# Will this change to a Trainium2 kernel pass its check?

The kernel runs 3 model parts in a row (falcon, hunyuan, whisper) on the 8 cores of one Trainium2 chip. It is written with Tile and Bass and kept as a source tree under src/, which a build step joins into one file. The check builds it, runs it in the instruction-level simulator with the race detector on, and compares the outputs with a reference. The source before the change passes.

## The change

~~~diff
--- a/src/common/arena.py
+++ b/src/common/arena.py
@@ -11,6 +11,7 @@
         return f"{name}_{self.serial}"
     def tile(self, name, shape, dtype, offset):
         assert offset + bytes_of(shape, dtype) <= END, (name, shape, offset)
+        print("TILE", self._name(name), shape, offset, bytes_of(shape, dtype))
         return self.sbuf.tile(list(shape), dtype, name=self._name(name), offset=offset)
     def bank(self, name, shape, dtype, bank):
         return self.psum.tile(list(shape), dtype, name=self._name(name), offset=BANK * bank)
--- a/src/common/layout.py
+++ b/src/common/layout.py
@@ -48,12 +48,13 @@
     xot=(1, 2), mxt=(3,), acc=(0, 1, 2),
     cacc=(0, 1), cs=(3, 4, 7, 3, 0, 1, 4, 7), css=(2,), ctp=(5,), cpv=(6,), m2t=(2,), coacc=(0, 1, 7),
     mean=(3,), var=(4,), gps=(5, 6, 5), bps=(7,), xps=(6, 7),
-    up=(0, 1, 2, 3, 4, 5), dn=(0, 1, 2, 3, 4, 5), sum=(0,),
+    up=(0, 1, 2, 3, 4, 5), dn=(0, 1, 2, 3, 4, 0, 1, 2, 3, 4, 0, 1, 2, 3, 4, 2, 3, 4),
 )
 WHISPER = dict(memT=R1, w_up=R0, w_down=R0 + 12800, w_coO=R0 + 25600, w_coC=R0 + 28160)
 WHISPER_EARLY = EARLY + [(R4 + 9280, R4 + 17856), (R1 + 25344, R3)]
-WHISPER_KEPT = [(R3, E2), (R1 + 15360, R1 + 16896), (R5, R5 + 11072), (R1 + 16896, R1 + 25344), (R0 + 29440, R5),
-                (R4, R4 + 9280), (R4 + 17856, R0), (R2, R2 + 16896), (R2 + 19712, R1)]
+WHISPER_BESIDE = [(R3, E2), (R1 + 15360, R1 + 16896), (R5, R5 + 11072), (R4 + 17856, R0), (R0 + 31744, R5)]
+WHISPER_BEHIND = [(R1 + 16896, R1 + 25344), (R0 + 29440, R0 + 31744), (R4, R4 + 9280), (R2, R2 + 16896), (R2 + 19712, R1)]
+WHISPER_KEPT = WHISPER_BESIDE + WHISPER_BEHIND
 WHISPER_BANKS = dict(
     lnA=(5,), hT=(7, 5), b_qkv=(2,), xres=(3,), qk=(6,), v=(7,),
     qkT=(5,), qkcT=(7,), s=(6, 5, 7), sPT=(6,), smix=(5,),
@@ -82,6 +83,9 @@
     ffn = _of(HUNYUAN, w_up=16896, part=8448, w_down=16896, gate=5632, hid=9216, t4=6336, xb=2112, u3=4608,
               recv=33792, cAll=16896, rall=3072, x2tok=2112)
     _apart("whisper's first weights beside hunyuan's ffn", ffn + HUNYUAN_KEPT + WHISPER_EARLY)
+    down = _of(HUNYUAN, part=8448, w_down=16896, hid=9216, t4=6336, recv=33792, x2tok=2112)
+    down += _of(WHISPER, memT=15360)
+    _apart("whisper's first stages beside hunyuan's down projection", down + HUNYUAN_KEPT + WHISPER_EARLY + WHISPER_BESIDE)
     late = _of(WHISPER, memT=15360, w_up=12800, w_down=12800, w_coO=2560, w_coC=1280)
     outg = (HUNYUAN["outg"], HUNYUAN["outg"] + 2816)
     _apart("whisper's x beside its own tiles", late + WHISPER_KEPT + WHISPER_EARLY + [outg])
--- a/src/hunyuan/ffn.py
+++ b/src/hunyuan/ffn.py
@@ -1,7 +1,8 @@
 from src.common.base import ALU, AXX, BF, ENG, F32, block
 from src.common.evacuate import ACT, copy, gelu, hi_lo
 from src.common.ordering import scoped
-from src.common.tensor import accumulate, chain
+from src.common.tensor import accumulate
+from src.common.topology import arms
 from src.hunyuan.config import D, HALF, HT, KT, NT, SL
 def alloc_ffn(k):
     k.hid = k.at("hid", [128, HT, NT, 128], BF)
@@ -38,7 +39,8 @@
     for kt in range(KT):
         for ht in range(HT):
             up_matmul(k, ups[ht], 0, ht, [kt])
-    meanwhile()
+        if kt in meanwhile:
+            meanwhile[kt]()
     for ht in range(HT):
         up_finish(k, ups[ht], 0, ht)
 @scoped
@@ -46,38 +48,45 @@
     up = k.bank("up", [128, 8, HALF], F32)
     up_matmul(k, up, 1, ht)
     up_finish(k, up, 1, ht)
-@scoped
-def down_matmul(k, tt):
-    nc = k.nc
-    part = k.part.next()
-    for c0, c1 in ((0, 512), (512, 1024), (1024, D)):
-        d = k.bank("dn", [128, 512], F32)
-        k.wdn.moving(nc, d[:, 0:c1 - c0], lambda ht: k.hid[:, ht, tt, :], slice(c0, c1))
-        copy(nc, ACT, part[:, c0:c1], d[:, 0:c1 - c0])
-    k.exchange.broadcast(k.recv[tt][:], part[:], alone=tt == NT - 1, rearrange="R p (S n) -> S p R n", sizes={"n": SL})
-@scoped
-def down_finish(k, tt, on_pe=False):
-    nc = k.nc
-    r, o = k.recv[tt], k.o.next()
-    if not on_pe:
-        t4 = k.t4.next()
-        nc.vector.tensor_tensor(t4[:], r[:, 0:4, :], r[:, 4:8, :], ALU.add)
-        nc.vector.tensor_tensor(t4[:, 0:2, :], t4[:, 0:2, :], t4[:, 2:4, :], ALU.add)
-        nc.vector.tensor_tensor(t4[:, 0, :], t4[:, 0, :], t4[:, 1, :], ALU.add)
-        total, t = t4[:, 0, :], t4[:, 1, :]
-    else:
-        ps, t = k.bank("sum", [128, SL], F32), k.t4.next()[:, 0, :]
-        chain(nc, ps[:], [(k.ident[:], r[:, i, :]) for i in range(8)])
-        total = ps[:]
-    nc.vector.tensor_tensor(t, total, k.gsl[:], ALU.mult)
-    nc.vector.tensor_tensor(o[:], t, k.x2tok[:, tt, :], ALU.add)
-    gather_rows(k, tt, o)
-def gather_rows(k, tt, o):
-    rows = k.outg[tt]
-    store = lambda: rows.store(k.nc.sync, k.out[block(tt), :])
-    if tt == 0:
-        rows.share(k.exchange, o[:])
-        store()
-    else:
-        rows.to_rank0(k.exchange, o[:], own=True, then=store, engines=(ENG.Pool, ENG.SP))
+class Down:
+    def __init__(self, k):
+        self.k, self.parts = k, {}
+        self.units = {f"D{tt}{c}": (lambda tt=tt, c=c: self.chunk(tt, c)) for tt in range(NT) for c in range(3)}
+    def chunk(self, tt, c):
+        k, nc = self.k, self.k.nc
+        if c == 0:
+            self.parts[tt] = k.part.next()
+        part, cols = self.parts[tt], slice(512 * c, min(512 * c + 512, D))
+        d = k.bank("dn", [128, 512], F32)[:, 0:cols.stop - cols.start]
+        k.wdn.moving(nc, d, lambda ht: k.hid[:, ht, tt, :], cols)
+        def out():
+            copy(nc, ACT, part[:, cols], d)
+            if cols.stop == D:
+                k.exchange.broadcast(k.recv[tt][:], part[:], rearrange="R p (S n) -> S p R n", sizes={"n": SL})
+        return out
+    def tile(self, tt):
+        with self.k.nc.named_scope(f"down_tile{tt}"):
+            for c in range(3):
+                self.chunk(tt, c)()
+    def finish(self, tt):
+        k, nc = self.k, self.k.nc
+        with nc.named_scope(f"down_finish{tt}"):
+            r, o, t4 = k.recv[tt], k.o.next(), k.t4.next()
+            nc.vector.tensor_tensor(t4[:], r[:, 0:4, :], r[:, 4:8, :], ALU.add)
+            nc.vector.tensor_tensor(t4[:, 0:2, :], t4[:, 0:2, :], t4[:, 2:4, :], ALU.add)
+            nc.vector.tensor_tensor(t4[:, 0, :], t4[:, 0, :], t4[:, 1, :], ALU.add)
+            nc.vector.tensor_tensor(t4[:, 1, :], t4[:, 0, :], k.gsl[:], ALU.mult)
+            nc.vector.tensor_tensor(o[:], t4[:, 1, :], k.x2tok[:, tt, :], ALU.add)
+            if tt == 0:
+                k.outg[tt].share(k.exchange, o[:])
+                k.outg[tt].store(nc.sync, k.out[block(tt), :])
+            else:
+                k.outg[tt].to_rank0(k.exchange, o[:], own=True)
+    def store(self, *tts):
+        k = self.k
+        with k.nc.named_scope("down_store"):
+            for _, rank in arms(k.tc, ENG.SP):
+                if rank == 0:
+                    for tt in tts:
+                        k.outg[tt].store(k.nc.sync, k.out[block(tt), :])
 
--- a/src/hunyuan/plan.py
+++ b/src/hunyuan/plan.py
@@ -10,7 +10,7 @@
     alloc_cross, co_part, cq_group, cq_norm, cross_scores, cross_turn, cross_values, plan_text, text_gain, text_kv,
     text_norm, text_share, text_turn, turn_mix2,
 )
-from src.hunyuan.ffn import alloc_ffn, down_finish, down_matmul, prepare_up, up_first, up_second
+from src.hunyuan.ffn import alloc_ffn, prepare_up, up_first, up_second
 from src.hunyuan.mod import mod_finish, mod_matvec, plan_wmod, silu_cond
 from src.hunyuan.norm2 import centre, deviation, gate_rows, own_gate, residual_rows, split_gate
 from src.hunyuan.oproj import load_own_rows, o_group, residual_base, square, turn_mix
@@ -150,7 +150,7 @@
     co_part(k, accs, 8, KT)
     mod_finish(k, k.m345[:, :, 2 * KT:3 * KT], k.modT[:, 3 * KT:4 * KT], k.vecT[:, 3 * KT:4 * KT])
     split_gate(k)
-def ffn(k, load_next):
+def ffn_up(k, load_next):
     nc = k.nc
     centre(k)
     for g in (0, 4, 8):
@@ -168,17 +168,11 @@
     prepare_up(k, 0, KT)
     own_gate(k)
     load_next()
-    up_first(k, lambda: residual_rows(k))
+    up_first(k, {4: lambda: residual_rows(k)})
+    for ht in range(HT):
+        up_second(k, ht)
+def down_tiles(k):
     k.recv = [k.at("recv", [128, 8, SL], BF, plus=2816 * i) for i in range(NT)]
     k.outg = [Rows(k.at("outg", [128, 8, SL], BF, plus=2816 * i)) for i in range(NT)]
-    k.exchange.open(Block([*k.recv, *k.outg], 12))
-    for ht in range(HT):
-        up_second(k, ht)
-    for tt in range(NT):
-        if tt >= 2:
-            down_finish(k, tt - 2)
-        down_matmul(k, tt)
-    warm_pe(k, 11, 7)
-    down_finish(k, 4)
-    down_finish(k, 5, on_pe=True)
+    return [*k.recv, *k.outg]
 
--- a/src/schedule.py
+++ b/src/schedule.py
@@ -1,7 +1,9 @@
+from src.common.exchange import Block
 from src.falcon import plan as falcon
 from src.falcon.context import Falcon
 from src.hunyuan import plan as hunyuan
 from src.hunyuan.context import Hunyuan
+from src.hunyuan.ffn import Down
 from src.whisper import plan as whisper
 from src.whisper.context import Whisper
 from src.whisper.loads import load_first as load_whisper
@@ -13,10 +15,13 @@
     hunyuan.to_self_attention(h)
     hunyuan.to_x1(h)
     hunyuan.to_x2(h)
-    hunyuan.ffn(h, load_next=lambda: load_whisper(w))
+    hunyuan.ffn_up(h, load_next=lambda: load_whisper(w))
+    tiles = [*hunyuan.down_tiles(h), *whisper.receive_tiles(w)]
+    program.exchange.open(Block(tiles, 12 + 20))
     whisper.take_rows(w, h.outg[0])
     whisper.start(w)
-    whisper.to_x1(w)
-    whisper.to_cross_mix(w)
+    down = Down(h)
+    whisper.to_x1(w, down)
+    whisper.to_cross_mix(w, down)
     whisper.to_output(w)
 
--- a/src/whisper/background.py
+++ b/src/whisper/background.py
@@ -5,7 +5,7 @@
 from src.whisper.config import HF, NF, NK
 from src.whisper.vectors import vector_units
 def background(k):
-    clash = lambda pending, name: pending[:1] == "T" and name[0] != "T" and pending[1] == name[1]
+    clash = lambda pending, name: pending[:1] == "T" and name[0] not in "TD" and pending[1] == name[1]
     return Background(k.stream, kv_units(k), clash, lambda: k.last)
 def kv_units(k):
     nc = k.nc
--- a/src/whisper/loads.py
+++ b/src/whisper/loads.py
@@ -22,10 +22,11 @@
     w_o = [Load(k.w_oO, [(k.w_oO[:, 0::2], wo[0:128]), (k.w_oO[:, 1::2], wo[192:320])])]
     w_o += [Load(k.w_oC, [(k.w_oC[:].rearrange("p q c -> p (q c)"), mid)])]
     w_qkv = [w.load(0) for w in k.w_qkv]
-    plan = [vectors(k), w_qkv, mem(0) + k.w_ck.loads(), mem(1, 2), w_o + mem(3)]
-    plan += [mem(4, 5) + k.w_cq.loads(), k.w_cv.loads()]
+    k.rest = [mem(3, 4), w_o + mem(5), k.w_cq.loads() + k.w_cv.loads()]
     k.first += [load.tile[:] for load in [*w_qkv, *k.w_ck.loads(), *k.w_cq.loads(), *k.w_cv.loads()]]
-    k.stream.section("whisper", plan)
+    k.stream.section("whisper", [vectors(k), w_qkv, mem(0) + k.w_ck.loads(), mem(1, 2)])
+def load_rest(k):
+    k.stream.section("whisper_rest", k.rest)
 def vectors(k):
     rows = [
         ("rowsA", D, ("g_a", "b_a")), ("rowsB", D, ("g_c", "b_c", "g_m", "b_m")),
--- a/src/whisper/plan.py
+++ b/src/whisper/plan.py
@@ -1,5 +1,4 @@
 from src.common.base import BF, F32, NC
-from src.common.exchange import Block
 from src.common.handover import Rows
 from src.whisper.background import background, swap_k, swap_v
 from src.whisper.config import CW, D, HF, NF, NK, T, TC
@@ -8,7 +7,7 @@
     co_projection, cross_mix, cross_norm, cross_out, cross_q, cross_q_tiles, cross_qc_tile, cross_scores,
     cross_softmax, cross_spread, cross_transpose, fold_cq, gather_cmix, spread_cq, swap_cq,
 )
-from src.whisper.loads import late_weights
+from src.whisper.loads import late_weights, load_rest
 from src.whisper.mlp import exchange_partials, final_residual, fold_up, gather_output, mlp, reduce_columns
 from src.whisper.project import o_projection, residual, residual_columns
 from src.whisper.self_attn import (
@@ -18,7 +17,7 @@
 from src.whisper.vectors import constants, feature_columns, late_constants, more_constants, qkv_bias, row_tables
 def take_rows(k, rows):
     k.x = rows.view(D, tokens=slice(0, T))
-def start(k):
+def receive_tiles(k):
     k.qkc_in = k.keep("qkc_in", [T, 2, 32], BF)
     k.cqc = k.keep("cqc", [T, 64], BF)
     k.MO = k.keep("MO", [128, NC, T], BF)
@@ -39,26 +38,36 @@
     shared = [
         k.qkc_in, k.cqc, k.MO, k.MC, k.X1, k.kx, k.kcr, k.vr, k.vo, k.CO, k.CM, k.X2, k.ST1, k.ST2, k.Y3, k.OUT,
     ]
+    k.first += [t[:] for t in shared if t is not k.OUT]
+    return shared
+def start(k):
     k.nc.scalar.preload_act_table_set("natural_log_exp_and_others")
     core_registers(k)
     constants(k)
-    k.exchange.open(Block(shared, 20))
-    k.first += [t[:] for t in shared if t is not k.OUT]
-def to_x1(k):
+def to_x1(k, down):
     k.bg = background(k)
+    k.bg.units.update(down.units)
     run, warm = k.bg.run, lambda n, bank=4: keep_warm(k, n, bank)
-    ln1_normalize(k)
+    down.tile(0)
+    down.tile(1)
     k.lnA, out = feature_columns(k, k.rowsA, "lnA", "lnA", F32)
     out()
-    warm(5)
+    qkv_bias(k)
+    down.finish(0)
+    load_rest(k)
+    down.tile(2)
+    down.finish(1)
+    more_constants(k)
+    down.tile(3)
+    ln1_normalize(k)
+    run("D40 D41")
     ln1_transpose(k)
-    warm(4)
-    qkv_bias(k)
+    run("D42")
     out = residual_columns(k)
     project_qkv(k, 0)
     project_qkv(k, 1)
     out()
-    more_constants(k)
+    down.finish(2)
     evacuate_qk(k)
     swap_c(k)
     project_qkv(k, 2)
@@ -67,36 +76,38 @@
     self_scores(k, 0)
     self_scores(k, 1)
     evacuate_v(k)
-    run("k_bias K00a K01a")
-    warm(2, 0)
+    run("k_bias K00a K01a D50")
     self_softmax(k, 0)
     self_softmax(k, 1)
     self_mix_transpose(k, (0, 1))
-    warm(1, 0)
     self_mix(k, (0, 1))
     gather_mixO(k)
-    run("K00b")
+    run("K00b D51")
     self_transposes_c(k)
     run("T10")
     self_scores(k, 2)
-    run("T11")
+    run("T11 D52")
     self_softmax(k, 2)
     run("K01b T20")
     self_mix_transpose(k, (2,))
-    warm(1)
     self_mix(k, (2,))
     gather_mixC(k)
     row_tables(k)
     late_constants(k)
     run("K10 K11 T21")
+    down.finish(3)
+    down.store(1, 2, 3)
     run("M0 own K20")
     k.res1 = residual(k, k.xb, 4, 0, "res1")
     o_projection(k, lambda: run("K21 T30"), lambda: run("T31"))
-def to_cross_mix(k):
+def to_cross_mix(k, down):
     bg, run, warm = k.bg, k.bg.run, lambda n, bank: keep_warm(k, n, bank)
     run("norms K30")
+    down.finish(4)
     run("T40 K31")
     fold_cq(k)
+    down.finish(5)
+    down.store(4, 5)
     bg.loads += late_weights(k)
     run("T41 M2")
     spread_cq(k)
~~~

## Review

The change moves whisper's receive tiles and first stages beside hunyuan's down projection. It alters bank lists and byte checks in src/common/layout.py. Where do the hunyuan and whisper tiles lie in SBUF and PSUM, and which extents does the file compare?

~~~text
$ cat -n src/common/layout.py | sed -n '1,80p'
1	KB = 1024
2	END = 207 * KB + 512
3	SHARED = (209920, END)
4	FALCON = dict(
5	    w_up0=0, w_up1=16 * KB,
6	    x_late=0,
7	    h_in=16 * KB,
8	    w_o=32 * KB,
9	    mix_in=48 * KB,
10	    outbuf=32 * KB,
11	    own=76 * KB,
12	    h2=64 * KB,
13	    x2=80 * KB,
14	    mix_src=88 * KB,
15	    x=92 * KB, xn=100 * KB, h=108 * KB, w_qkv=124 * KB, v=148 * KB, ka=153 * KB, qa=161 * KB, pt=169 * KB,
16	    mix=181 * KB, junk=182 * KB,
17	    w_up2=92 * KB, w_up3=108 * KB, w_down1=124 * KB, w_down2=140 * KB, recv=156 * KB, part=168 * KB,
18	    rest=181 * KB,
19	)
20	FALCON_KEPT = [(189 * KB, SHARED[0])]
21	FALCON_BANKS = dict(acc=(0, 1), s0=(2,), s1=(3,), st=(4,), pv=(6, 7))
22	R4 = 0
23	R0 = R4 + 24640
24	R5 = R0 + 32768
25	E1 = R5 + 13824
26	R2 = E1 + 21440
27	R1 = R2 + 34144
28	R3 = R1 + 30976
29	E2 = R3 + 16896
30	E3 = E2 + 23904
31	HUNYUAN = dict(
32	    wmod01=R2, bm01r=R2 + 11264, wqkv=R2 + 16896, bqkvr=R2 + 28512, cond=R2 + 29568, hrows=R2 + 29920,
33	    hT=R2, xh=R3, wmod2=R3 + 11264,
34	    w_o=R1, w_cq=R0, w_co=R2, qT=R4, kT=R4 + 3072, V=R4 + 6144, pt=R4 + 8288, mix=R4 + 22112,
35	    memx=R5, memT=R5 + 4096, wckv=R5 + 8192,
36	    wmod345=R0, p=R4, cpt=R4 + 4096, mix2=R4 + 7168, mix2T=R4 + 9984, q2=R4 + 12096, x2b=R4 + 13632, csq=R4 + 15744,
37	    qc=R5, cT=R5 + 3072, x2rows=R5 + 5184, rall=R5 + 8000, x2tok=R5 + 11072, cAll=R3,
38	    w_up=R1, part=R1 + 16896, w_down=R0, gate=R0 + 16896, hid=R0 + 22528,
39	    t4=R4, o=R4 + 5632, xb=R4 + 7168, u3=R4 + 17856, recv=R2, outg=R2 + 16896,
40	)
41	EARLY = [(E1, R2), (E2, E3)]
42	HUNYUAN_KEPT = [(E3, SHARED[0])]
43	HUNYUAN_BANKS = dict(
44	    condT=(5,), modps=(6, 7, 3), b01ps=(5,), bqkvps=(6,), turnh=(7,), turnv=(6,),
45	    tp=(0, 1, 2), qk=(3, 4), vv=(5, 6), tq=(7,),
46	    se=(0, 1, 2, 3, 4, 5, 0, 1, 2, 0, 1, 5), s=(0, 1), st=(2, 4), row=(7,), pv=(6,),
47	    ttp=(0, 1), kv=(4, 5), tkn=(6,),
48	    xot=(1, 2), mxt=(3,), acc=(0, 1, 2),
49	    cacc=(0, 1), cs=(3, 4, 7, 3, 0, 1, 4, 7), css=(2,), ctp=(5,), cpv=(6,), m2t=(2,), coacc=(0, 1, 7),
50	    mean=(3,), var=(4,), gps=(5, 6, 5), bps=(7,), xps=(6, 7),
51	    up=(0, 1, 2, 3, 4, 5), dn=(0, 1, 2, 3, 4, 5), sum=(0,),
52	)
53	WHISPER = dict(memT=R1, w_up=R0, w_down=R0 + 12800, w_coO=R0 + 25600, w_coC=R0 + 28160)
54	WHISPER_EARLY = EARLY + [(R4 + 9280, R4 + 17856), (R1 + 25344, R3)]
55	WHISPER_KEPT = [(R3, E2), (R1 + 15360, R1 + 16896), (R5, R5 + 11072), (R1 + 16896, R1 + 25344), (R0 + 29440, R5),
56	                (R4, R4 + 9280), (R4 + 17856, R0), (R2, R2 + 16896), (R2 + 19712, R1)]
57	WHISPER_BANKS = dict(
58	    lnA=(5,), hT=(7, 5), b_qkv=(2,), xres=(3,), qk=(6,), v=(7,),
59	    qkT=(5,), qkcT=(7,), s=(6, 5, 7), sPT=(6,), smix=(5,),
60	    memT=(0, 1), kv=(2, 3, 4), kv_late=(6, 7),
61	    x=(5, 6), gram=(7,),
62	    cqrows=(0,), cqgb=(5,), cq=(7,), cqT=(7,), cqcT=(5,),
63	    cs=(0, 3), PT=(0, 3, 1, 4), norm=(0,), co=(2,), coc=(5,),
64	    upgb=(4,), x2t=(7,), up=(0, 1, 2, 3, 4), dn=(7, 5, 0), ln3=(6,), red=(4,),
65	)
66	def _apart(what, spans):
67	    spans = sorted(spans)
68	    for (_, end), (start, _) in zip(spans, spans[1:]):
69	        assert end <= start, (what, end, start)
70	def _of(places, **sizes):
71	    return [(places[key], places[key] + size) for key, size in sizes.items()]
72	def check():
73	    for kept in (FALCON_KEPT, HUNYUAN_KEPT + EARLY, WHISPER_KEPT + WHISPER_EARLY):
74	        _apart("spans of a layer", kept + [SHARED])
75	    down = _of(FALCON, w_up0=32 * KB, outbuf=32 * KB, h2=12 * KB, own=3 * KB, x2=8 * KB, w_down1=32 * KB,
76	               recv=24 * KB, rest=8 * KB)
77	    first = _of(HUNYUAN, wmod01=11264, bm01r=5632, wqkv=11616, bqkvr=1056, cond=352, hrows=192)
78	    _apart("hunyuan's first weights beside falcon's down phase", down + FALCON_KEPT + first)
79	    x = [(FALCON["outbuf"], FALCON["outbuf"] + 24 * KB)]
80	    norm = _of(HUNYUAN, hT=16896, xh=11264, wmod2=5632, w_o=30976, memx=13824, qT=8288)
~~~

The lines shown gave the places: recv at R2, outg at R2 + 16896, dn and whisper banks. Memory placement is decided where tiles get allocated. How do keep, at and bank in src/common/arena.py place a tile?

~~~text
$ cat -n src/common/arena.py | sed -n '1,61p'
1	from src.common.base import bytes_of
2	from src.common.layout import END
3	BANK = 2048
4	class Arena:
5	    def __init__(self, tc, stack):
6	        self.sbuf = stack.enter_context(tc.sbuf_pool(name="arena", bufs=1))
7	        self.psum = stack.enter_context(tc.psum_pool(name="banks", bufs=1))
8	        self.serial = 0
9	    def _name(self, name):
10	        self.serial += 1
11	        return f"{name}_{self.serial}"
12	    def tile(self, name, shape, dtype, offset):
13	        assert offset + bytes_of(shape, dtype) <= END, (name, shape, offset)
14	        return self.sbuf.tile(list(shape), dtype, name=self._name(name), offset=offset)
15	    def bank(self, name, shape, dtype, bank):
16	        return self.psum.tile(list(shape), dtype, name=self._name(name), offset=BANK * bank)
17	class Frame:
18	    def __init__(self, arena, spans):
19	        self.arena, self.spans = arena, [list(span) for span in spans]
20	    def take(self, size):
21	        for span in self.spans:
22	            if span[0] + size <= span[1]:
23	                span[0] += size
24	                return span[0] - size
25	        raise MemoryError(f"{size} bytes, left: {self.spans}")
26	    def tile(self, name, shape, dtype):
27	        return self.arena.tile(name, shape, dtype, self.take(bytes_of(shape, dtype)))
28	class Ring:
29	    def __init__(self, arena, name, shape, dtype, offset=0, n=1, banks=None):
30	        self.arena, self.name, self.shape, self.dtype = arena, name, shape, dtype
31	        self.offset, self.banks, self.turn = offset, banks, 0
32	        self.n = n if banks is None else len(banks)
33	    def next(self):
34	        k, self.turn = self.turn % self.n, self.turn + 1
35	        if self.banks is not None:
36	            return self.arena.bank(self.name, self.shape, self.dtype, self.banks[k])
37	        return self.arena.tile(self.name, self.shape, self.dtype, self.offset + k * bytes_of(self.shape, self.dtype))
38	class Memory:
39	    def __init__(self, arena, places, kept, banks, **frames):
40	        self.arena, self.places, self.banks = arena, places, banks
41	        self.kept = Frame(arena, kept)
42	        self.frames = {name: Frame(arena, spans) for name, spans in frames.items()}
43	        self.taken = dict.fromkeys(banks, 0)
44	    def at(self, key, shape, dtype, name=None, plus=0):
45	        return self.arena.tile(name or key, shape, dtype, self.places[key] + plus)
46	    def keep(self, name, shape, dtype, frame=None):
47	        return self.frame(frame).tile(name, shape, dtype)
48	    def frame(self, name):
49	        return self.kept if name is None else self.frames[name]
50	    def ring(self, key, shape, dtype, n=1, frame=None):
51	        if key in self.banks:
52	            return Ring(self.arena, key, shape, dtype, banks=self.banks[key])
53	        if key in self.places:
54	            return Ring(self.arena, key, shape, dtype, self.places[key], n)
55	        return Ring(self.arena, key, shape, dtype, self.frame(frame).take(n * bytes_of(shape, dtype)), n)
56	    def bank(self, key, shape, dtype, at=None, name=None):
57	        if at is None:
58	            banks = self.banks[key]
59	            at = banks[self.taken[key] % len(banks)]
60	            self.taken[key] += 1
61	        return self.arena.bank(name or key, shape, dtype, at)
~~~

In the arena lines SBUF tiles come from the pool arena and PSUM tiles from the pool banks, both at an offset, and frames take the first span that fits. The change also gives Down units to the background planner. Where is class Background defined?

~~~text
$ grep -rnE 'class |Background|\.first\b|k\.ahead|def ahead|tile_critical|tile_release|\.last\b' src
src/hunyuan/context.py:5:class Hunyuan(Context):
src/whisper/cross_attn.py:12:    k.last = nc.tensor.matmul(rows[:], lhsT=k.second[:], rhs=k.b_cq[:], start=False, stop=True)
src/whisper/mlp.py:107:    for ap in k.first:
src/whisper/plan.py:46:    k.first += [t[:] for t in shared if t is not k.OUT]
src/whisper/loads.py:12:    k.mem = [k.ahead(f"mem{f}", [128, D], BF) for f in range(NF)]
src/whisper/loads.py:14:    k.w_oO = k.ahead("w_oO", [128, NC, CW], BF)
src/whisper/loads.py:15:    k.w_oC = k.ahead("w_oC", [128, 2, CW], BF)
src/whisper/loads.py:27:    k.first += [load.tile[:] for load in [*w_qkv, *k.w_ck.loads(), *k.w_cq.loads(), *k.w_cv.loads()]]
src/whisper/loads.py:37:        tile = k.ahead(name, [len(inputs), width], BF)
src/whisper/loads.py:40:    k.b_qkv = k.ahead("b_qkv", [1, 3 * CW], BF)
src/whisper/background.py:3:from src.common.planner import Background
src/whisper/background.py:9:    return Background(k.stream, kv_units(k), clash, lambda: k.last)
src/whisper/background.py:20:            k.last = turn(nc, [(pt[:, a, :], k.mem[f][:, 5 * half + a :: NK]) for a in range(5)], k.ident)
src/whisper/background.py:30:            k.last = k.w_ck.stationary(nc, cell["ps"][:], of_mem, cols, range(5 * half, 5 * half + 5))
src/whisper/background.py:61:            k.last = k.w_cv.moving(nc, ps[:], lambda a: k.memT[:, a, block(f)], ts=range(0, 5))
src/whisper/background.py:64:            k.last = k.w_cv.moving(nc, ps[:], lambda a: k.memT[:, a, block(f)], ts=range(5, NK))
src/whisper/context.py:7:class Whisper(Context):
src/whisper/context.py:12:        self.first = []
src/whisper/context.py:13:    def ahead(self, name, shape, dtype):
src/whisper/context.py:15:        self.first.append(tile[:])
src/common/evacuate.py:24:class Drain:
src/common/evacuate.py:37:        with self.tc.tile_critical(name=name, done=done):
src/common/handover.py:3:class Rows:
src/common/arena.py:4:class Arena:
src/common/arena.py:17:class Frame:
src/common/arena.py:28:class Ring:
src/common/arena.py:38:class Memory:
src/common/stream.py:4:class Load(NamedTuple):
src/common/stream.py:10:class Gate:
src/common/stream.py:13:class Stream:
src/common/stream.py:31:        with nc.named_scope("load_" + name), self.tc.tile_critical(name="load_" + name, done=done):
src/common/constants.py:4:class Constants:
src/common/vectors.py:4:class Stack:
src/common/weights.py:8:class Weight:
src/common/exchange.py:6:class Block(NamedTuple):
src/common/exchange.py:9:class Move(NamedTuple):
src/common/exchange.py:18:class Group:
src/common/exchange.py:24:class Exchange:
src/common/context.py:10:class Program:
src/common/context.py:21:class Context:
(52 lines in all)
~~~

PSUM bank turns remain open. How do whisper's background units use banks, and how does kv_units return deferred evacuations?

~~~text
$ cat -n src/whisper/background.py | sed -n '1,80p'
1	from src.common.base import ALU, BF, F32, block
2	from src.common.evacuate import ACT, DVE, copy, shift
3	from src.common.planner import Background
4	from src.common.tensor import turn
5	from src.whisper.config import HF, NF, NK
6	from src.whisper.vectors import vector_units
7	def background(k):
8	    clash = lambda pending, name: pending[:1] == "T" and name[0] != "T" and pending[1] == name[1]
9	    return Background(k.stream, kv_units(k), clash, lambda: k.last)
10	def kv_units(k):
11	    nc = k.nc
12	    k.memT = k.at("memT", [128, NK, HF], BF)
13	    k.kn = k.keep("kn", [128, 2 * HF], BF)
14	    k.vn = k.keep("vn", [128, NF, 320], BF)
15	    k.b_ckf = k.keep("b_ckf", [128, 3])
16	    k.kv = "kv"
17	    def transpose(f, half):
18	        def unit():
19	            pt = k.bank("memT", [128, 5, 128], BF)
20	            k.last = turn(nc, [(pt[:, a, :], k.mem[f][:, 5 * half + a :: NK]) for a in range(5)], k.ident)
21	            dst = k.memT[:, 5 * half : 5 * half + 5, block(f)]
22	            return lambda: copy(nc, (DVE, ACT)[half], dst, pt[:])
23	        return unit
24	    def k_heads(f, n):
25	        cell = {}
26	        dst, bias = k.kn[:, block(NF * n + f)], k.b_ckf[:, n : n + 1]
27	        cols = slice(192 * n, 192 * n + 128)
28	        def multiply(half):
29	            of_mem = lambda a: k.memT[:, a, block(f)]
30	            k.last = k.w_ck.stationary(nc, cell["ps"][:], of_mem, cols, range(5 * half, 5 * half + 5))
31	        def first():
32	            cell["ps"] = k.bank(k.kv, [128, 128], F32)
33	            multiply(0)
34	        def second():
35	            multiply(1)
36	            ps = cell["ps"]
37	            return lambda: shift(nc, (DVE, ACT)[n], dst, ps[:], bias)
38	        def whole():
39	            first()
40	            return second()
41	        return first, second, whole
42	    def k_middle(f):
43	        def unit():
44	            ps = k.bank(k.kv, [128, 128], F32)
45	            for a in range(NK):
46	                for b in range(2):
47	                    nc.tensor.matmul(
48	                        ps[64 * b : 64 * b + 64, :], lhsT=k.w_ck.row(a)[:, 128:192], rhs=k.memT[:, a, block(f + b)],
49	                        start=a == 0, stop=a == NK - 1,
50	                    )
51	            def out():
52	                for b in range(2):
53	                    half = slice(64 * b, 64 * b + 64)
54	                    shift(nc, ACT, k.kco[0:64, block(f + b)], ps[half, :], k.b_ckf[half, 2:3])
55	            return out
56	        return unit
57	    def v_block(f):
58	        cell = {}
59	        def first():
60	            cell["ps"] = ps = k.bank(k.kv, [128, 320], F32)
61	            k.last = k.w_cv.moving(nc, ps[:], lambda a: k.memT[:, a, block(f)], ts=range(0, 5))
62	        def second():
63	            ps = cell["ps"]
64	            k.last = k.w_cv.moving(nc, ps[:], lambda a: k.memT[:, a, block(f)], ts=range(5, NK))
65	            return lambda: nc.vector.tensor_tensor(out=k.vn[:, f, :], in0=ps[:], in1=k.b_cvb[:], op=ALU.add)
66	        return [first, second]
67	    k_bias, norms, own, v_bias = vector_units(k)
68	    units = dict(k_bias=k_bias, norms=norms, own=own, v_bias=v_bias)
69	    for f in range(NF):
70	        v = v_block(f)
71	        for n in range(2):
72	            units[f"T{f}{n}"] = transpose(f, n)
73	            for part, unit in zip(("a", "b", ""), k_heads(f, n)):
74	                units[f"K{f}{n}{part}"] = unit
75	            units[f"V{f}{n}"] = v[n]
76	        if f % 2 == 0:
77	            units[f"M{f}"] = k_middle(f)
78	    return units
79	def swap_k(k, lo, hi):
80	    at = block(lo, hi - lo)
~~~

Those lines showed the transposes, K and V units. Background sits in src/common/planner.py per the import. How does it order a unit's out call, its loads and its clashes?

~~~text
$ cat -n src/common/planner.py | sed -n '78,131p'
78	    def run(self):
79	        waits, users, avail, held = {}, {}, [], {}
80	        for o in self.ops:
81	            pending = [d for d in o.deps if d.end is None]
82	            for d in pending:
83	                users.setdefault(d, []).append(o)
84	            if pending:
85	                waits[o] = len(pending)
86	            else:
87	                avail.append(o)
88	        self.ops = []
89	        while avail:
90	            o, eng, start = self._pick(avail)
91	            avail.remove(o)
92	            for tag in o.opens:
93	                turn = self.turn[tag]
94	                held[o, tag], self.slots[tag][turn] = turn, None
95	                self.turn[tag] = (turn + 1) % len(self.slots[tag])
96	            cost, emit = o.ways[eng]
97	            o.engine, o.end = eng, start + cost
98	            self.clock[eng] = o.end
99	            self.log.append((start, o.end, eng, o.name))
100	            o.last = emit()
101	            if o.pace:
102	                wait_for(self.tc, o.last, o.pace.last, "pacing")
103	            for opener, tag in o.closes:
104	                assert (opener, tag) in held, f"planner: {o.name} closes {opener.name}, which holds no bank"
105	                self.slots[tag][held.pop((opener, tag))] = o.end + SEM_US
106	            for u in users.get(o, ()):
107	                waits[u] -= 1
108	                if not waits[u]:
109	                    del waits[u]
110	                    avail.append(u)
111	        assert not waits, "planner: unreachable ops, such as " + next(iter(waits)).name
112	def in_order(words, jobs):
113	    for word in words.split():
114	        jobs[word[0]](*map(int, word[1:]))
115	class Background:
116	    def __init__(self, stream, units, clash, mark):
117	        self.stream, self.units, self.clash, self.mark = stream, units, clash, mark
118	        self.evacuate, self.pending = None, ""
119	        self.loads = []
120	    def run(self, names, load=True):
121	        for name in names.split():
122	            assert not self.clash(self.pending, name), (self.pending, name)
123	            after = self.units.pop(name)()
124	            self.settle()
125	            self.evacuate, self.pending = after, name
126	            if self.loads and load:
127	                self.stream.behind([self.loads.pop(0)], self.mark())
128	    def settle(self):
129	        if self.evacuate:
130	            self.evacuate()
131	        self.evacuate, self.pending = None, ""
~~~

Vector units, constants and bias stages of whisper also allocate kept tiles and banks. Which ones do the lines of src/whisper/vectors.py show?

~~~text
$ cat -n src/whisper/vectors.py | sed -n '1,80p'
1	import concourse.bass as bass
2	from src.common.base import ALU, AXX, BF, F32
3	from src.common.constants import causal_mask
4	from src.common.evacuate import ACT, DVE, copy
5	from src.common.tensor import spread_row, to_column
6	from src.whisper.config import CW, EPS, NA, NB, NK, T, TC
7	def constants(k):
8	    nc = k.nc
9	    k.zeros, k.ones = k.consts.zeros(nc.vector), k.consts.ones(nc.vector)
10	    k.mask = k.keep("mask", [T, T], BF)
11	    nc.gpsimd.memset(k.mask[:], 0.0)
12	    causal_mask(nc, k.mask[:])
13	    k.second = k.keep("second", [1, 2], BF)
14	    nc.vector.memset(k.second[:, 0:1], 0.0)
15	    nc.vector.memset(k.second[:, 1:2], 1.0)
16	    k.eps = k.consts.eps(EPS, nc.vector)
17	    k.QA, k.QB, k.QC = (k.keep(n, [128, 120], BF) for n in ("QA", "QB", "QC"))
18	    for t in (k.QA, k.QB, k.QC):
19	        nc.vector.memset(t[:], 0.0)
20	def more_constants(k):
21	    nc = k.nc
22	    k.identf = k.keep("identf", [128, 128])
23	    nc.vector.tensor_copy(k.identf[:], k.ident[:])
24	    k.every16 = k.keep("every16", [128, 16], BF)
25	    with nc.allow_low_precision("sums of one 1 and zeros"):
26	        nc.vector.tensor_reduce(
27	            out=k.every16[:], in_=k.ident[:].rearrange("p (r s) -> p s r", s=16), axis=AXX, op=ALU.add
28	        )
29	def late_constants(k):
30	    k.minus_half = k.consts.minus_half(k.nc.gpsimd)
31	    for t in (k.kco, k.kcr):
32	        k.nc.gpsimd.memset(t[64:128, :], 0.0)
33	    k.mark["cleared"] = k.nc.gpsimd.memset(k.OUT[:], 0.0)
34	def row_tables(k):
35	    nc = k.nc
36	    k.sel = k.keep("sel", [120, 2, 128], BF)
37	    k.tok = k.keep("tok", [120, 2, T], BF)
38	    k.tokC = k.keep("tokC", [120, TC], BF)
39	    nc.gpsimd.memset(k.sel[:], 1.0)
40	    nc.gpsimd.memset(k.tok[:], 0.0)
41	    nc.gpsimd.memset(k.tokC[:], 0.0)
42	    def select(ap, op, fill, base, mult, step):
43	        n = ap.shape[1]
44	        nc.gpsimd.affine_select(
45	            out=ap, in_=ap, compare_op=op, fill=fill, base=base, pattern=[[step, n]], channel_multiplier=mult
46	        )
47	    for j, n in enumerate((NA, NB)):
48	        select(k.sel[:, j, 0:64], ALU.is_ge, 0.0, n - 1, -1, 0)
49	        select(k.sel[:, j, 64:128], ALU.is_ge, 0.0, -n, 1, 0)
50	        cols = k.tok[:, j, 0:NA] if j == 0 else k.tok[:, j, NA:T]
51	        select(cols, ALU.not_equal, 1.0, 0, 1, -1)
52	        select(cols, ALU.not_equal, 1.0, -n, 1, -1)
53	    select(k.tokC[:], ALU.not_equal, 1.0, -2 * NB, 1, -1)
54	def qkv_bias(k):
55	    nc = k.nc
56	    ps = k.bank("b_qkv", [T, 3, CW], F32)
57	    spread_row(nc, ps[:], k.ones, k.b_qkv[:].rearrange("p (n c) -> p n c", n=3))
58	    k.b_qkvb = k.keep("b_qkv_bc", [T, 3, CW], BF)
59	    copy(nc, ACT, k.b_qkvb[:], ps[:])
60	def feature_columns(k, rows, name, key, dtype):
61	    nc = k.nc
62	    n = rows.shape[0]
63	    ps = k.bank(key, [128, NK, n], F32)
64	    for a in range(NK):
65	        nc.tensor.matmul(ps[:, a, :], lhsT=rows[:, a::NK], rhs=k.ident[:n, :n], start=True, stop=True)
66	    cols = k.keep(name, [128, NK, n], dtype)
67	    return cols, lambda: copy(nc, DVE, cols[:], ps[:])
68	def own_columns(k, m):
69	    return bass.ds(k.col0 + m, CW // 2, 2)
70	def vector_units(k):
71	    nc = k.nc
72	    def k_bias():
73	        ps = k.bank(k.kv, [128, 3], F32)
74	        for n in range(2):
75	            to_column(nc, ps[:, n : n + 1], k.b_ck[:, 192 * n : 192 * n + 128], k.ones)
76	        for lo in (0, 64):
77	            to_column(nc, ps[lo : lo + 64, 2:3], k.b_ck[:, 128:192], k.ones)
78	        return lambda: copy(nc, DVE, k.b_ckf[:], ps[:])
79	    def norms():
80	        k.lnB, out = feature_columns(k, k.rowsB, "lnB", k.kv, BF)
~~~

Settling comes after the next unit in Background.run, and kv banks are 2, 3, 4, dn[15:18] too: K00 holds bank 3 as D51 opens it, K01 bank 4 as D52 opens it. What happens when a pool tile covers a live one? Which lines under docs describe fixed offsets?

~~~text
$ grep -rnE 'pool\.tile\([^)]*offset|overlapping bytes|tiles? (that )?overlap' docs
(library or docs, not printed)
~~~

Docs 02-tile.md lines 48 to 56 describe hand placement and the wait of a tile's first write for earlier covered tiles. What happens there when the earlier tile is used again after the overlap begins?

~~~text
$ cat -n docs/trainium-docs/programming-models/02-tile.md | sed -n '44,75p'
(library or docs, not printed)
~~~

Line 48 says a first write waits for earlier covered tiles' last use. It matters whether k.kv and k.bank really resolve to one counter per key per layer. Which banks and Memory does src/common/context.py hand each layer?

~~~text
$ cat -n src/common/context.py | sed -n '1,39p'
1	from src.common.arena import Arena
2	from src.common.base import F32, P
3	from src.common.constants import Constants
4	from src.common.evacuate import Drain
5	from src.common.exchange import Exchange
6	from src.common.layout import check
7	from src.common.stream import Stream
8	from src.common.tensor import warm
9	from src.common.topology import CoreIndex
10	class Program:
11	    def __init__(self, tc, ins, outs, stack):
12	        self.tc, self.nc, self.ins, self.outs = tc, tc.nc, ins, outs
13	        check()
14	        self.arena = Arena(tc, stack)
15	        self.stream = Stream(tc)
16	        stack.enter_context(tc.manual_schedule())
17	        self.exchange = Exchange(tc, stack)
18	        self.consts = Constants(tc.nc, self.arena)
19	        self.drain = Drain(tc)
20	        self.core = CoreIndex()
21	class Context:
22	    def __init__(self, program, name, out, memory):
23	        self.tc, self.nc, self.out = program.tc, program.nc, program.outs[out]
24	        self.arena, self.stream, self.exchange = program.arena, program.stream, program.exchange
25	        self.consts, self.core, self.ident = program.consts, program.core, program.consts.ident
26	        self.drain = program.drain
27	        self.ins = {k[len(name) + 1 :]: v for k, v in program.ins.items() if k.startswith(name + "_")}
28	        self.memory, self.rings = memory, {}
29	        self.at, self.bank = memory.at, memory.bank
30	    def keep(self, name, shape, dtype=F32, frame=None):
31	        return self.memory.keep(name, shape, dtype, frame)
32	    def ring(self, key, shape, dtype, n=1, frame=None):
33	        return self.memory.ring(key, shape, dtype, n, frame)
34	    def warm(self, n, bank, operand):
35	        warm(self.nc, n, [self.bank("warm", [P, 512], F32, at=bank)[:]], operand)
36	    def next(self, key, shape, dtype, n):
37	        if key not in self.rings:
38	            self.rings[key] = self.ring(key, shape, dtype, n)
39	        return self.rings[key].next()
~~~

context.py line 16 enters manual_schedule, lines 28 and 29 give each layer the bank method of its own memory, which counts per key (arena.py lines 58 to 60). The rule on order within an engine decides whether D52 can run behind K01b. Which lines of 02-tile.md state what manual_schedule keeps in order?

~~~text
$ grep -rnE 'manual_schedule|program order|written order' docs/trainium-docs/programming-models/02-tile.md
(library or docs, not printed)
~~~

K01a and K01b write through w_ck.stationary, lines 28 to 40 of background.py. Does src/common/weights.py issue PE matmuls straight into the given PSUM tile, and moving likewise for Down?

~~~text
$ cat -n src/common/weights.py | sed -n '1,42p'
1	from src.common.base import BF, P
2	from src.common.stream import Load
3	from src.common.tensor import chain
4	def rows_apart(src):
5	    return src.rearrange("(t p) c -> p t c", p=P)
6	def rows_along(src, n):
7	    return src.rearrange("(p t) c -> p t c", t=n)
8	class Weight:
9	    def __init__(self, k, key, src, n, cols, per=None, whole=False, plus=0, name=None, frame=None):
10	        self.n, self.cols, self.per = n, cols, per or n
11	        self.src = src if callable(src) else lambda t0, m: src[:, t0 : t0 + m, :]
12	        def place(t0, m):
13	            if key in k.memory.places:
14	                return k.at(key, [P, m, cols], BF, name, plus + 2 * cols * t0)
15	            return k.keep(name or key, [P, m, cols], BF, frame)
16	        one, self.chunks = place(0, n) if whole else None, []
17	        for t0 in range(0, n, self.per):
18	            m = min(self.per, n - t0)
19	            tile = one if whole else place(t0, m)
20	            self.chunks.append((tile, tile[:, t0 : t0 + m, :] if whole else tile[:], t0, m))
21	    def row(self, t):
22	        _, part, t0, _ = self.chunks[t // self.per]
23	        return part[:, t - t0, :]
24	    def load(self, i, queue=None, cols=None):
25	        tile, part, t0, m = self.chunks[i]
26	        if cols is None:
27	            return Load(tile, [(part, self.src(t0, m))], queue)
28	        return Load(tile, [(part[:, :, cols], self.src(t0, m)[:, :, cols])], queue)
29	    def loads(self, split=1):
30	        if split == 1:
31	            return [self.load(i) for i in range(len(self.chunks))]
32	        width = self.cols // split
33	        ranges = [slice(lo, lo + width) for lo in range(0, self.cols, width)]
34	        return [self.load(i, cols=cols) for i in range(len(self.chunks)) for cols in ranges]
35	    def _ends(self, ts, last):
36	        return dict(first=ts[0] == 0, last=ts[-1] == self.n - 1 if last is None else last)
37	    def stationary(self, nc, out, act, cols=slice(None), ts=None, last=None):
38	        ts = ts or range(self.n)
39	        return chain(nc, out, [(self.row(t)[:, cols], act(t)) for t in ts], **self._ends(ts, last))
40	    def moving(self, nc, out, act, cols=slice(None), ts=None, last=None):
41	        ts = ts or range(self.n)
42	        return chain(nc, out, [(act(t), self.row(t)[:, cols]) for t in ts], **self._ends(ts, last))
~~~

If bank kv was counted by another key first, K00 would lie elsewhere. Which lines in src take a kv bank or read k.kv?

~~~text
$ grep -rnE 'k\.kv\b|bank\(key|bank\("kv|bank\("dn"|feature_columns\(' src
src/hunyuan/cross.py:30:    kv = k.bank("kv", [128, 2, SL], F32)
src/hunyuan/ffn.py:54:        d = k.bank("dn", [128, 512], F32)
src/whisper/mlp.py:27:    dn = [k.bank("dn", [128, n, T], F32) for n in (5, 3, 2)]
src/whisper/plan.py:51:    k.lnA, out = feature_columns(k, k.rowsA, "lnA", "lnA", F32)
src/whisper/plan.py:112:    k.kv = "kv_late"
src/whisper/vectors.py:60:def feature_columns(k, rows, name, key, dtype):
src/whisper/vectors.py:63:    ps = k.bank(key, [128, NK, n], F32)
src/whisper/vectors.py:73:        ps = k.bank(k.kv, [128, 3], F32)
src/whisper/vectors.py:80:        k.lnB, out = feature_columns(k, k.rowsB, "lnB", k.kv, BF)
src/whisper/vectors.py:83:        ps = k.bank(k.kv, [80, 2, 7], F32)
src/whisper/vectors.py:92:        ps = k.bank(k.kv, [128, 320], F32)
src/whisper/background.py:16:    k.kv = "kv"
src/whisper/background.py:32:            cell["ps"] = k.bank(k.kv, [128, 128], F32)
src/whisper/background.py:44:            ps = k.bank(k.kv, [128, 128], F32)
src/whisper/background.py:60:            cell["ps"] = ps = k.bank(k.kv, [128, 320], F32)
~~~

The grep gave the kv users: k_bias (vectors.py line 73) and the K units come first, so K01a takes kv[2] = bank 4. D52 takes dn[17] = 4 before K01b. Kept-tile fit, the early residual_rows and the 32 slots were not fully read. Does the build refuse this as a cycle?

## Verdict

1. The change makes chunks D50, D51 and D52 of the down projection background units inside whisper's to_x1, and gives dn the banks ending 2, 3, 4.
2. Before, the down projection ran ahead of whisper, so dn and kv tiles were not open together.
3. Now kv = (2, 3, 4) is taken by k_bias (2), K00a (3) and K01a (4). D50, D51, D52 are chunks 15, 16, 17, hence banks 2, 3, 4.
4. D50: K00a's run settles k_bias first, so k_bias's tile in bank 2 needs nothing written behind D50.
5. D51: K00b's matmuls precede it; the evacuation is written after D51 (planner.py lines 121 to 125) by DVE (background.py line 37). A wait, likely no cycle.
6. D52, the heaviest risk: K01a left half an accumulation in bank 4. D52 is written before K01b, which continues the same tile (background.py lines 34 to 37). A first write waits for the covered tile's last use (02-tile.md line 48). context.py line 16 enters manual_schedule, which keeps written order (02-tile.md line 184). D52 waits for the evacuation, which waits for K01b, queued behind D52: a cycle, refused as a deadlock (line 206).
7. Layout spans: recv ends at R2 + 33792, below R1; the printed spans stay apart. Still open, weighed lower: the fit of all kept tiles, kept tiles over part in WHISPER_BEHIND, the early residual_rows, the 32 slots, stores to rank 0.

Forecast: deadlock.

## The check

~~~text
tile_stack_falcon_hunyuan_whisper.py: 50 modules, 3420 lines
E   concourse.bass_interp.DeadlockException: Deadlock detected!
E   Tile dn_1308_18319 (needed by I-18320, InstMatmult from src/common/tensor.py:3) is waiting for a slot of tag 'offset=8192 bytes=2048 bufs=1 align_bytes=32' of pool 'banks' (bufs=1); all of that tag's slots are held by kv_1291_18246.
E   If the tiles on a line above must be live at the same time, raise bufs= for their tag or give some of them another tag.
E   If tiles on the same bytes must be live at the same time, give one of them other bytes, for example with offset= or a larger ring window.
Core 0 deadlocked waiting for tile slot dn_1308_18319 (space=PSUM, bytes=262144, tag=Some("offset=8192 bytes=2048 bufs=1 align_bytes=32_banks_98")) in I-18320
(cores stuck: [0]; every core's waits and its program are in check.log)
1 failed
~~~

## Finding the cause

The message names a dn tile at offset 8192, bank 4, held by a kv tile, as the K01 and D52 order suggested. Does check.log hold lines on part, x2tok, t4 and the kept whisper tiles?

~~~text
$ grep -rnE 'TILE (part|recv|outg|x2tok|t4|o_|hid|qk|v_|xn|hT|kn|vn|b_qkv|ident|xres|xb|res1|s_|sP|MO|tok|sel)' check.log
(95 lines in all)
~~~

The log may also list what each engine waits for. Which waits name dn_ or kv_ tiles or parked instructions in check.log?

~~~text
$ grep -rnE 'waiting|held by|dn_13|kv_12|Deadlock' check.log
548:Core 0, ins I-18321, InstMatmult from src/common/tensor.py:3 deadlocked waiting for instruction I-18320, InstMatmult from src/common/tensor.py:3 to start in instruction I-18321
549:Core 0, ins I-18322, InstMatmult from src/common/tensor.py:3 deadlocked waiting for instruction I-18321, InstMatmult from src/common/tensor.py:3 to start in instruction I-18322
550:Core 0, ins I-18323, InstMatmult from src/common/tensor.py:3 deadlocked waiting for instruction I-18322, InstMatmult from src/common/tensor.py:3 to start in instruction I-18323
551:Core 0, ins I-18324, InstMatmult from src/common/tensor.py:3 deadlocked waiting for instruction I-18323, InstMatmult from src/common/tensor.py:3 to start in instruction I-18324
552:Core 0, ins I-18325, InstMatmult from src/common/tensor.py:3 deadlocked waiting for instruction I-18324, InstMatmult from src/common/tensor.py:3 to start in instruction I-18325
553:Core 0, ins I-18330, InstMatmult from src/common/tensor.py:3 deadlocked waiting for instruction I-18325, InstMatmult from src/common/tensor.py:3 to start in instruction I-18330
554:Core 0, ins I-18331, InstMatmult from src/common/tensor.py:3 deadlocked waiting for instruction I-18330, InstMatmult from src/common/tensor.py:3 to start in instruction I-18331
555:Core 0, ins I-18332, InstMatmult from src/common/tensor.py:3 deadlocked waiting for instruction I-18331, InstMatmult from src/common/tensor.py:3 to start in instruction I-18332
556:Core 0, ins I-18333, InstMatmult from src/common/tensor.py:3 deadlocked waiting for instruction I-18332, InstMatmult from src/common/tensor.py:3 to start in instruction I-18333
557:Core 0, ins I-18334, InstMatmult from src/common/tensor.py:3 deadlocked waiting for instruction I-18333, InstMatmult from src/common/tensor.py:3 to start in instruction I-18334
558:Core 0, ins I-18335, InstTensorCopy from src/common/evacuate.py:4 deadlocked waiting for instruction I-18325, InstMatmult from src/common/tensor.py:3 to complete in instruction I-18335
559:Core 0, ins I-18336, InstRemoteDMABroadcastHostgenTriggerAnt from src/common/exchange.py:55 deadlocked waiting for instruction I-18335, InstTensorCopy from src/common/evacuate.py:4 to complete in instruction I-18336
560:Core 0, ins I-18337, InstRemoteWaitInc from src/common/exchange.py:58 deadlocked waiting for instruction I-18336, InstRemoteDMABroadcastHostgenTriggerAnt from src/common/exchange.py:55 to complete in instruction I-18337
561:Core 0, ins I-18339, InstMatmult from src/common/tensor.py:12 deadlocked waiting for instruction I-18334, InstMatmult from src/common/tensor.py:3 to start in instruction I-18339
562:Core 0, ins I-18340, InstMatmult from src/common/tensor.py:12 deadlocked waiting for instruction I-18339, InstMatmult from src/common/tensor.py:12 to start in instruction I-18340
563:Core 0, ins I-18341, InstMatmult from src/common/tensor.py:12 deadlocked waiting for instruction I-18339, InstMatmult from src/common/tensor.py:12 to start in instruction I-18341
[cut]
~~~

The log shows I-18321 waiting for I-18320 to start and more PE matmuls behind it; the message names a single tile slot for I-18320. What does check.log hold ahead of these waits?

~~~text
$ cat -n check.log | sed -n '400,479p'
442	INFO:   [tile-dce] test_tile_stack_falcon_hunyuan_whisper: removed unused tile 'm8a_154' (IR name 'm8a_154_181', tag 'offset=198720 bytes=32 bufs=1 align_bytes=32_arena_95', space SB): no instruction reads or writes it
443	INFO:   [tile-dce] test_tile_stack_falcon_hunyuan_whisper: removed unused tile 'm8a_160' (IR name 'm8a_160_184', tag 'offset=198688 bytes=32 bufs=1 align_bytes=32_arena_95', space SB): no instruction reads or writes it
444	INFO:   [tile-dce] test_tile_stack_falcon_hunyuan_whisper: removed unused tile 'm8a_166' (IR name 'm8a_166_187', tag 'offset=198720 bytes=32 bufs=1 align_bytes=32_arena_95', space SB): no instruction reads or writes it
445	INFO:   [tile-sched] seeded slot tags at schedule_block entry: 420
~~~

Which lines follow line 479?

~~~text
$ cat -n check.log | sed -n '480,548p'
548	Core 0, ins I-18321, InstMatmult from src/common/tensor.py:3 deadlocked waiting for instruction I-18320, InstMatmult from src/common/tensor.py:3 to start in instruction I-18321
~~~

The bank choice for D51 and D52 depends on which banks sPT, smix, qkcT and s hold while they are pending. Which lines of self_attn.py, 75 to 112, take banks there?

~~~text
$ cat -n src/whisper/self_attn.py | sed -n '75,112p'
75	        out=k.s_nm[:, hh], in0=k.s_mx[:, hh], scalar1=-SCALE, scalar2=None, op0=ALU.mult
76	    )
77	def self_softmax(k, h):
78	    nc = k.nc
79	    hh = slice(h, h + 1)
80	    exp_rows(nc, k.sP[:, h, :], k.s_ps[h][:], k.s_nm[:, hh], SCALE, k.s_sum[:, hh])
81	    nc.vector.reciprocal(out=k.s_rl[:, hh], in_=k.s_sum[:, hh])
82	    nc.vector.tensor_scalar(
83	        out=k.sP[:, h, :], in0=k.sP[:, h, :], scalar1=k.s_rl[:, hh], scalar2=None, op0=ALU.mult
84	    )
85	def self_mix_transpose(k, heads):
86	    nc = k.nc
87	    n = len(heads)
88	    tag = "O" if n == 2 else "C"
89	    pp = k.bank("sPT", [T, n, T], BF)
90	    k.sPT = k.keep("sPT" + tag, [T, n, T], BF)
91	    turn(nc, [(pp[:, j, :], k.sP[:, h, :]) for j, h in enumerate(heads)], k.ident)
92	    copy(nc, DVE, k.sPT[:], pp[:])
93	def self_mix(k, heads):
94	    nc = k.nc
95	    if len(heads) == 2:
96	        mo = k.bank("smix", [128, 2, T], F32)
97	        for j in range(2):
98	            nc.tensor.matmul(
99	                mo[:, j, :], lhsT=k.v[:, bass.ds(k.o_at, 128)], rhs=k.sPT[:, j, :], start=True, stop=True
100	            )
101	        k.mixO = k.keep("mixO", [128, T], BF)
102	        copy(nc, DVE, k.mixO[0:64, :], mo[0:64, 0, :])
103	        copy(nc, ACT, k.mixO[64:128, :], mo[64:128, 1, :])
104	    else:
105	        mc = k.bank("smix", [32, T], F32)
106	        nc.tensor.matmul(mc[:, :], lhsT=k.v[:, bass.ds(k.c_at, 32)], rhs=k.sPT[:, 0, :], start=True, stop=True)
107	        k.mixC = k.keep("mixC", [32, T], BF)
108	        copy(nc, DVE, k.mixC[:], mc[:])
109	def gather_mixO(k):
110	    k.exchange.broadcast(k.MO[:], k.mixO[:], "local", repeat="R p t -> S p R t")
111	def gather_mixC(k):
112	    k.exchange.broadcast(k.MC[:], k.mixC[:], "local", repeat="R (s q) t -> S (R s) q t", sizes=dict(s=16, q=2))
~~~

The changed dn line in layout.py ends after the dn list, since the change drops the sum bank along with the PE sum. Lines 77 to 108 of self_attn.py name no bank key with 2, 3 or 4. Does the build accept bank 2 for D52?

The message names a dn tile at offset 8192, which is bank 4 of 2048 bytes, held by a kv tile and needed by a PE matmul. In whisper's kv = (2, 3, 4), k_bias takes bank 2, K00a bank 3 and K01a bank 4. The change ends dn with 2, 3, 4, so D52, the chunk with index 17, takes bank 4. In to_x1 it is written in run("T11 D52"), before K01b in run("K01b T20"). K01a has left a half sum there, which K01b finishes and its evacuation reads. Under manual_schedule the PE keeps the written order, so D52 waits for a last use that K01b, queued behind it, must bring about. Bank 2 is free then: D50 is evacuated in K00b's run, and K10 takes bank 2 after D52's evacuation.

~~~diff
--- a/src/common/layout.py
+++ b/src/common/layout.py
@@ -48,7 +48,7 @@
     xot=(1, 2), mxt=(3,), acc=(0, 1, 2),
     cacc=(0, 1), cs=(3, 4, 7, 3, 0, 1, 4, 7), css=(2,), ctp=(5,), cpv=(6,), m2t=(2,), coacc=(0, 1, 7),
     mean=(3,), var=(4,), gps=(5, 6, 5), bps=(7,), xps=(6, 7),
-    up=(0, 1, 2, 3, 4, 5), dn=(0, 1, 2, 3, 4, 0, 1, 2, 3, 4, 0, 1, 2, 3, 4, 2, 3, 4),
+    up=(0, 1, 2, 3, 4, 5), dn=(0, 1, 2, 3, 4, 0, 1, 2, 3, 4, 0, 1, 2, 3, 4, 2, 3, 2),
 )
 WHISPER = dict(memT=R1, w_up=R0, w_down=R0 + 12800, w_coO=R0 + 25600, w_coC=R0 + 28160)
 WHISPER_EARLY = EARLY + [(R4 + 9280, R4 + 17856), (R1 + 25344, R3)]
~~~

The build should get past D52, because bank 2 is released by D50's evacuation, which is written before D52. The tile slot deadlock should be gone and the kernel likely passes; the sources of the broadcasts remain the least read part.

~~~text
tile_stack_falcon_hunyuan_whisper.py: 50 modules, 3420 lines
Relative error of output 0 in the simulator: 4.741e-03
Relative error of output 1 in the simulator: 5.486e-03
Relative error of output 2 in the simulator: 7.070e-03
1 passed
~~~

## Why

In `src/common/layout.py` the change ends `dn` with banks 2, 3, 4, and whisper's `kv` is (2, 3, 4). `k_bias`, K00a and K01a take those in turn, so K01's unfinished sum holds bank 4. In `to_x1` D52, also in bank 4, is written before K01b. The PE keeps that order, so K01b's matmuls stand behind D52, while D52's tile waits for K01's evacuation, which needs K01b. The build stopped at a `dn` tile at offset 8192 whose slot a `kv` tile held; moving just D52 to bank 2 made the check pass.

In these runs a `dn` chunk written between the two halves of a K sum in the same bank failed, while the source before the change and the version with that chunk in another bank passed.

Read before the verdict: src/common/layout.py:1-80, src/common/arena.py:1-61, src/whisper/background.py:1-80, src/common/planner.py:78-131, src/whisper/vectors.py:1-80, docs/trainium-docs/programming-models/02-tile.md:44-75, src/common/context.py:1-39, src/common/weights.py:1-42.
